# Will this change to a Trainium2 kernel pass its check?

The kernel runs 3 model parts in a row (tinystar, lstm, stablelm) on the 8 cores of one Trainium2 chip. It is written with Tile and Bass and kept as a source tree under src/, which a build step joins into one file. The check builds it, runs it in the instruction-level simulator with the race detector on, and compares the outputs with a reference. The source before the change passes.

## The change

~~~diff
--- a/src/duet.py
+++ b/src/duet.py
@@ -1,5 +1,6 @@
 from src.common import norm
 from src.common.order import Section
+from src.common.types import Act
 from src.lstm import cell, project, start, steps
 from src.stablelm import attend, heads, load, output
 class Duet:
@@ -65,39 +66,50 @@
             if n == 3:
                 norm.power(lanes, c, sl, self.exchange.cc.last_trigger)
         with Section(lanes, "last_rows") as s:
+            s.act.mark(lanes.nc.scalar.activation(c.spark[:], c.minus_half[:], Act.Exp))
+            s.done(s.act, c.spark, c.minus_half)
             heads.spread(s, self.arena, self.c, self.sl)
             self.stream.pump(s, len(self.stream.loads) - self.stream.sent)
-            self.keys.turn(s, 32 - self.keys.next)
             self.project(3)(s)
         outputs.rows(self.exchange, ls, 3)
         outputs.store_tokens()
         outputs.store_rows()
-        with Section(lanes, "decode") as s:
-            d = attend.Decode(s, arena, c, sl)
-            d.prepare()
-            for g in range(4):
-                d.scores(g)
-            for g in range(4):
-                d.rows(g)
-                d.top(g)
-                if g:
-                    d.spread(g - 1)
-                d.weigh(g)
-            d.spread(3)
-            for g in range(3):
-                d.mix(g)
-            d.new_weights(0)
-            d.take(0)
-            d.take(1)
-            d.finish(0)
-            d.mix(3)
-            d.new_weights(1)
-            d.take(2)
-            d.take(3)
-            d.finish(1)
+        self.decode()
         for half in range(2):
             self.exchange.gather(sl.mixall[half][:].rearrange("p r u b -> p r (u b)"), sl.mixt[half][:].rearrange("p u b -> p (u b)"))
         for half in range(2):
             output.run(lanes, arena, c, sl, half)
         self.exchange.gather(sl.y2all[:], sl.y2[:])
+    def decode(self):
+        with Section(self.lanes, "decode") as s:
+            d = attend.Decode(s, self.arena, self.c, self.sl)
+            weights = lambda g: (d.rows(g), d.top(g), d.weigh(g))
+            d.prepare()
+            d.scores(0)
+            d.scores(1)
+            weights(0)
+            self.keys.turn(s, 24 - self.keys.next)
+            weights(1)
+            d.spread(0)
+            d.scores(2)
+            self.keys.turn(s, 4)
+            d.spread(1)
+            weights(2)
+            self.keys.turn(s, 4)
+            d.scores(3)
+            d.mix(0)
+            weights(3)
+            d.spread(2)
+            d.mix(1)
+            d.spread(3)
+            d.mix(2)
+            d.new_weights(0)
+            d.new_weights(1)
+            d.take(0)
+            d.take(1)
+            d.finish(0)
+            d.mix(3)
+            d.take(2)
+            d.take(3)
+            d.finish(1)
 
--- a/src/stablelm/attend.py
+++ b/src/stablelm/attend.py
@@ -61,9 +61,11 @@
         s.dve.wait_self()
         src = p.back[:, g, :].rearrange("p (r s b) -> p r s b", r=2, s=2)
         out = p.px[g][:].rearrange("p r (h s) b -> p h r s b", s=2)
-        for h, (lane, do) in enumerate(((s.act, nc.scalar.copy), (s.dve, nc.vector.tensor_copy)) * 2):
+        for h in range(HEADS):
+            lane, do = (s.dve, nc.vector.tensor_copy) if h == 1 else (s.act, nc.scalar.copy)
             rows = slice(h * PER, (h + 1) * PER)
-            lane.wait(s.dve, s.dve.n if lane is s.act and h == 0 else 0)
+            if h == 0:
+                lane.wait(s.dve, s.dve.n)
             n = lane.mark(do(out[rows, h], src[rows]))
             self.spreads.setdefault(g, {})[lane] = n
         s.done(s.act, p.turned, p.stat, p.weights, p.back, p.px[g])
~~~

## Review

The diff moves key turns into the decode section, splits spreading between engines differently, and adds an early activation. The question here is how src/duet.py orders the sections around the change.

~~~text
$ cat -n src/duet.py | sed -n '1,80p'
1	from src.common import norm
2	from src.common.order import Section
3	from src.lstm import cell, project, start, steps
4	from src.stablelm import attend, heads, load, output
5	class Duet:
6	    def __init__(self, lanes, arena, c, ls, sl, keys, stream, exchange):
7	        self.lanes, self.arena, self.c, self.ls, self.sl, self.stream, self.exchange = lanes, arena, c, ls, sl, stream, exchange
8	        self.keys = keys
9	        self.own = [lanes.dma(f"own{i}") for i in range(5)]
10	    def turn(self, n):
11	        return lambda s: self.keys.turn(s, n)
12	    def pump(self, n):
13	        return lambda s: self.stream.pump(s, n)
14	    def drive(self, i, quarters, step=(0, 1)):
15	        return lambda s: cell.drive(s, self.arena, self.c, self.ls, i, quarters, step)
16	    def second_drive(self, s):
17	        s.pe.wait(s.dve, s.dve.n)
18	        self.drive(0, range(4), (1,))(s)
19	    def by_step(self, n):
20	        return lambda s: s.give(("inputs", n // 2), s.dve, cell.by_step(s, s.dve, self.ls, n // 2, n % 2))
21	    def own_inputs(self, i):
22	        def piece(s):
23	            s.sp.wait(s.dve, s.dve.n)
24	            project.own_columns(s, self.c, self.ls, i, self.own[i])
25	        return piece
26	    def project(self, i):
27	        return lambda s: project.pair(s, self.arena, self.c, self.ls, i, 7)
28	    def first_rows(self, s):
29	        project.first_rows(s, self.arena, self.c, self.ls, 6)
30	    def statistics(self, s):
31	        heads.statistics(s, self.sl)
32	        load.own_input(s, self.c, self.sl, self.own[4])
33	    def turned(self, s):
34	        heads.turned(s, self.arena, self.c, self.sl)
35	    def qkv(self, part):
36	        return lambda s: heads.project(s, self.arena, self.c, self.sl, part)
37	    def rotate(self, s):
38	        heads.rotate(s, self.sl)
39	    def pieces(self):
40	        low, high = (0, 1), (2, 3)
41	        return (
42	            (self.pump(2), self.second_drive, self.own_inputs(0), self.by_step(2), self.by_step(3), self.drive(1, low)),
43	            (self.pump(2), self.own_inputs(1), self.drive(1, high), self.turn(3)),
44	            (self.pump(2), self.project(0), self.first_rows, self.by_step(4), self.by_step(5), self.drive(2, low)),
45	            (self.pump(2), self.own_inputs(2), self.drive(2, high), self.statistics, self.turn(3)),
46	            (self.pump(2), self.by_step(6), self.by_step(7), self.drive(3, low), self.turned),
47	            (self.pump(2), self.own_inputs(3), self.drive(3, high), self.qkv(0)),
48	            (self.pump(2), self.project(1), self.qkv(1)),
49	            (self.pump(2), self.project(2), self.qkv(2), self.rotate),
50	        )
51	    def sends(self):
52	        ls, sl, gather = self.ls, self.sl, self.exchange.gather
53	        inputs = lambda n: lambda: start.send_inputs(ls, self.exchange, n)
54	        rows = lambda i: lambda: self.outputs.rows(self.exchange, ls, i)
55	        tokens = lambda: self.outputs.tokens(self.exchange, ls)
56	        return ((inputs(4),), (inputs(5),), (lambda: gather(sl.x[:], ls.first[:]), inputs(6)), (inputs(7),), (rows(0),), (), (rows(1),),
57	                (rows(2), tokens))
58	    def run(self, x, outputs):
59	        self.outputs = outputs
60	        lanes, arena, c, ls, sl = self.lanes, self.arena, self.c, self.ls, self.sl
61	        start.turned(lanes, arena, c, ls, x, self.exchange)
62	        start.start_state(lanes, arena, c, ls)
63	        for n, (pieces, sends) in enumerate(zip(self.pieces(), self.sends())):
64	            steps.run(lanes, arena, c, ls, n, self.exchange, self.turn(5), pieces, sends)
65	            if n == 3:
66	                norm.power(lanes, c, sl, self.exchange.cc.last_trigger)
67	        with Section(lanes, "last_rows") as s:
68	            heads.spread(s, self.arena, self.c, self.sl)
69	            self.stream.pump(s, len(self.stream.loads) - self.stream.sent)
70	            self.keys.turn(s, 32 - self.keys.next)
71	            self.project(3)(s)
72	        outputs.rows(self.exchange, ls, 3)
73	        outputs.store_tokens()
74	        outputs.store_rows()
75	        with Section(lanes, "decode") as s:
76	            d = attend.Decode(s, arena, c, sl)
77	            d.prepare()
78	            for g in range(4):
79	                d.scores(g)
80	            for g in range(4):
~~~

The diff changes the spread function of src/stablelm/attend.py and reorders the calls to it. The question here is which tiles the Decode methods in lines 1 to 80 read and write, and with what waits.

~~~text
$ cat -n src/stablelm/attend.py | sed -n '1,80p'
1	from src.common.types import P, Act, Alu, Axis
2	from src.stablelm.config import CHUNK, E, GROUPS, HEADS, OWN, PER, SCALE
3	from src.stablelm.heads import regroup
4	class Decode:
5	    def __init__(self, s, arena, c, p):
6	        self.s, self.nc, self.arena, self.c, self.p = s, s.lanes.nc, arena, c, p
7	        self.scored, self.turned, self.weighed, self.spreads, self.mixed, self.taken = ({} for _ in range(6))
8	    def prepare(self):
9	        s, p = self.s, self.p
10	        for px in p.px:
11	            s.dve.mark(self.nc.vector.memset(px[:], 0.0))
12	        s.done(s.dve, *p.px)
13	    def scores(self, g):
14	        s, nc, p = self.s, self.nc, self.p
15	        ps = self.arena.bank(g)
16	        for b in range(g * PER, (g + 1) * PER):
17	            keys = p.keys[b // CHUNK]
18	            for pair in range(2):
19	                at = (2 * (b % PER) + pair) * 8
20	                last = nc.tensor.matmul(ps[:, at:at + 8], lhsT=keys[:, b % CHUNK, pair * P:(pair + 1) * P], rhs=p.qx[:, :, b],
21	                                        start=at == 0, stop=at == 504, skip_group_check=True)
22	        self.scored[g] = s.pe.mark(last)
23	        s.done(s.pe, p.qx, self.arena.pairs[g // 2], *p.keys[2 * g:2 * g + 2])
24	    def rows(self, g):
25	        s, nc, p = self.s, self.nc, self.p
26	        src = self.arena.bank(g).rearrange("p (b r h s) -> p h r s b", r=2, h=HEADS, s=2)
27	        out = p.quarters[:, g, :].rearrange("p (r s b) -> p r s b", r=2, s=2)
28	        for h, (lane, do) in enumerate(((s.act, nc.scalar.copy), (s.dve, nc.vector.tensor_copy)) * 2):
29	            rows = slice(h * PER, (h + 1) * PER)
30	            lane.wait(s.pe, self.scored[g])
31	            lane.mark(do(out[rows], src[rows, h]))
32	            s.done(lane, p.quarters, self.arena.pairs[g // 2])
33	        s.dve.wait(s.act, s.act.n)
34	        s.dve.wait_self()
35	        s.dve.mark(nc.vector.transpose(p.turned[:, g, :], p.quarters[:, g, :]))
36	    def top(self, g):
37	        s, nc, p = self.s, self.nc, self.p
38	        base = p.stat[:, 1, g:g + 1]
39	        s.dve.wait_self()
40	        s.dve.mark(nc.vector.reduce_max(base, p.turned[:, g, :], axis=Axis.X))
41	        s.dve.wait_self()
42	        self.turned[g] = s.dve.mark(nc.vector.tensor_scalar(base, base, p.stat[:, 0, g:g + 1], -SCALE, Alu.max, Alu.mult))
43	    def weigh(self, g):
44	        s, nc, p = self.s, self.nc, self.p
45	        col = lambda i: p.stat[:, i, g:g + 1]
46	        s.act.wait(s.dve, self.turned[g])
47	        s.act.mark(nc.scalar.activation(p.weights[:, g, :], p.turned[:, g, :], Act.Exp, bias=col(1), scale=SCALE, accum_out=col(3)))
48	        self.weighed[g] = s.act.mark(nc.scalar.activation(col(2), col(0), Act.Exp, bias=col(1), scale=SCALE))
49	    def spread(self, g):
50	        s, nc, p = self.s, self.nc, self.p
51	        col = lambda i: p.stat[:, i, g:g + 1]
52	        s.dve.wait(s.act, self.weighed[g])
53	        s.dve.mark(nc.vector.tensor_tensor(col(4), col(3), col(2), Alu.add))
54	        s.dve.wait_self()
55	        s.dve.mark(nc.vector.reciprocal(col(4), col(4)))
56	        s.dve.wait_self()
57	        s.dve.mark(nc.vector.tensor_scalar(p.weights[:, g, :], p.weights[:, g, :], col(4), None, Alu.mult))
58	        s.dve.mark(nc.vector.tensor_tensor(col(5), col(2), col(4), Alu.mult))
59	        s.dve.wait_self()
60	        s.dve.mark(nc.vector.transpose(p.back[:, g, :], p.weights[:, g, :]))
61	        s.dve.wait_self()
62	        src = p.back[:, g, :].rearrange("p (r s b) -> p r s b", r=2, s=2)
63	        out = p.px[g][:].rearrange("p r (h s) b -> p h r s b", s=2)
64	        for h, (lane, do) in enumerate(((s.act, nc.scalar.copy), (s.dve, nc.vector.tensor_copy)) * 2):
65	            rows = slice(h * PER, (h + 1) * PER)
66	            lane.wait(s.dve, s.dve.n if lane is s.act and h == 0 else 0)
67	            n = lane.mark(do(out[rows, h], src[rows]))
68	            self.spreads.setdefault(g, {})[lane] = n
69	        s.done(s.act, p.turned, p.stat, p.weights, p.back, p.px[g])
70	        s.done(s.dve, p.turned, p.stat, p.weights, p.back, p.px[g])
71	    def mix(self, g):
72	        s, nc, p = self.s, self.nc, self.p
73	        s.claim(s.pe, 4 + g)
74	        for lane, n in self.spreads[g].items():
75	            s.pe.wait(lane, n)
76	        ps = self.arena.bank(4 + g)[:, 0:8 * PER]
77	        for b in range(g * PER, (g + 1) * PER):
78	            values, at = p.values[b // CHUNK], b % PER * 8
79	            s.arrived(s.pe, values)
80	            for pair in range(2):
~~~

Those lines show that Decode.scores in src/stablelm/attend.py (lines 13 to 23) reads p.keys and writes arena.bank(g) with no wait of its own, and that mix claims 4 + g. The diff places keys.turn between scores and spreads of the decode section. The question here is where the keys class and the other users of keys lie in src/.

~~~text
$ grep -rnE 'keys|Keys' src
src/duet.py:6:    def __init__(self, lanes, arena, c, ls, sl, keys, stream, exchange):
src/duet.py:8:        self.keys = keys
src/duet.py:11:        return lambda s: self.keys.turn(s, n)
src/duet.py:70:            self.keys.turn(s, 32 - self.keys.next)
src/tinystar/layers.py:3:def run(lanes, arena, c, p, stream, exchange, ins, between, before_last, keys):
src/tinystar/layers.py:6:        project.run(lanes, arena, c, p, l, keys)
src/tinystar/layers.py:17:        ffn.run(lanes, arena, c, p, l, keys, stream, ((1, 8), (1, 12))[l])
src/tinystar/project.py:24:def keys_values(s, arena, p, l, tiles):
src/tinystar/project.py:60:        keys_values(s, arena, p, l, tiles)
src/tinystar/attend.py:13:    def keys(self):
src/tinystar/attend.py:36:        keys = p.kvall[self.l][:].rearrange("p r (j i) -> p j r i", i=16)
src/tinystar/attend.py:41:            nc.tensor.matmul(out[:, 0:tiles * P], lhsT=lhs, rhs=keys[:, b:b + tiles], start=True, stop=not last)
src/tinystar/attend.py:146:                a.keys()
src/schedule.py:12:from src.stablelm.keys import Keys
src/schedule.py:20:    halves = stablelm_load.cache(sl.keys, ins["stablelm_k_past"], 2)
src/schedule.py:21:    keys = [halves[i:i + 2] for i in range(0, len(halves), 2)]
src/schedule.py:30:    return [*first, wkv, *keys[0], w_q1, w_o1, *keys[1], *second[3:9], w_back, w_in, *keys[2], *keys[3], *second[9:], *keys[4], *start,
src/schedule.py:31:            *(half for pair in keys[5:] for half in pair), *values, w_o]
src/schedule.py:40:    keys = Keys(lanes, arena, c, sl)
src/schedule.py:50:        tinystar.run(lanes, arena, c, ts, stream, exchange, ins, between, before_last, keys)
src/schedule.py:51:        Duet(lanes, arena, c, ls, sl, keys, stream, exchange).run(ts.x, outputs)
src/common/arena.py:9:    "keys": (96 * KB + 47616, 64 * KB),
src/common/order.py:30:        self.lanes, self.name, self.keys, self.credits, self.arrivals = lanes, name, {}, {}, {}
src/common/order.py:38:        self.guard = self.lanes.tc.tile_critical(name=self.name, done=self.keys)
src/common/order.py:63:                self.keys.setdefault((lane.sem, min(n, lane.n)), []).extend(t[:] for t in tensors)
src/common/order.py:66:                    self.keys.setdefault((lane.sem, lane.n), []).extend(t[:] for t in self.ends.get(lane, {}).values())
src/build.py:68:        self.imports = list(dict.fromkeys([m for m, _, _ in self.names.values()] + list(self.modules.values())))
src/stablelm/plan.py:18:        keys = arena.region("keys")
src/stablelm/plan.py:19:        self.keys = [keys.take(f"sl_k{i}", [P, CHUNK, RUN], BF16) for i in range(BATCH // CHUNK)]
src/stablelm/attend.py:17:            keys = p.keys[b // CHUNK]
src/stablelm/attend.py:20:                last = nc.tensor.matmul(ps[:, at:at + 8], lhsT=keys[:, b % CHUNK, pair * P:(pair + 1) * P], rhs=p.qx[:, :, b],
src/stablelm/attend.py:23:        s.done(s.pe, p.qx, self.arena.pairs[g // 2], *p.keys[2 * g:2 * g + 2])
src/stablelm/keys.py:4:class Keys:
src/stablelm/keys.py:14:            tensor = self.p.keys[q * BLOCK // CHUNK]
~~~

The lines of src/stablelm/attend.py use Section with wait, mark, done, claim and arrived, and src/duet.py imports Section from src/common/order.py. The question here is what those methods wait for and how a section begins and ends.

~~~text
$ cat -n src/common/order.py | sed -n '1,80p'
1	class Lane:
2	    def __init__(self, engine, sem):
3	        self.engine, self.sem, self.n, self.seen = engine, sem, 0, {}
4	    def mark(self, inst, by=1):
5	        inst.then_inc(self.sem, by)
6	        self.n += by
7	        return self.n
8	    def wait(self, other, n):
9	        if n > self.seen.get(other, 0):
10	            self.engine.wait_ge(other.sem, n)
11	            self.seen[other] = n
12	    def wait_self(self):
13	        self.wait(self, self.n)
14	class Lanes:
15	    def __init__(self, tc):
16	        nc = tc.nc
17	        self.tc, self.nc = tc, nc
18	        self.pe = Lane(nc.tensor, tc.alloc_semaphore("lane_pe"))
19	        self.act = Lane(nc.scalar, tc.alloc_semaphore("lane_act"))
20	        self.dve = Lane(nc.vector, tc.alloc_semaphore("lane_dve"))
21	        self.pool = Lane(nc.gpsimd, tc.alloc_semaphore("lane_pool"))
22	        self.sp = Lane(nc.sync, None)
23	        self.dmas = []
24	    def dma(self, name):
25	        lane = Lane(None, self.tc.alloc_semaphore(name))
26	        self.dmas.append(lane)
27	        return lane
28	class Section:
29	    def __init__(self, lanes, name):
30	        self.lanes, self.name, self.keys, self.credits, self.arrivals = lanes, name, {}, {}, {}
31	        self.ends, self.hands = {}, []
32	        self.pe, self.act, self.dve, self.pool, self.sp = lanes.pe, lanes.act, lanes.dve, lanes.pool, lanes.sp
33	    def _all(self):
34	        return [self.pe, self.act, self.dve, self.pool, self.sp, *self.lanes.dmas]
35	    def __enter__(self):
36	        for lane in self._all():
37	            lane.n, lane.seen = 0, {}
38	        self.guard = self.lanes.tc.tile_critical(name=self.name, done=self.keys)
39	        self.guard.__enter__()
40	        return self
41	    def done(self, lane, *tensors):
42	        self.ends.setdefault(lane, {}).update((t.name, t) for t in tensors)
43	    def hand(self, lane, *tensors, skip=0):
44	        self.hands.append((lane, lane.n + skip, tensors))
45	    def give(self, what, lane, n=None):
46	        self.credits.setdefault(what, []).append((lane, lane.n if n is None else n))
47	    def claim(self, lane, *what):
48	        for one in what:
49	            for other, n in self.credits.pop(one, ()):
50	                lane.wait(other, n)
51	    def arrived(self, lane, tensor):
52	        for dma, n in self.arrivals.get(tensor.name, ()):
53	            lane.wait(dma, n)
54	    def load(self, lane, out, in_, *tensors, engine=None, run=None):
55	        cap = {"max_dma_last_dim": run} if run else {}
56	        n = lane.mark((engine or self.lanes.nc.sync).dma_start(out=out, in_=in_, **cap), 16)
57	        if tensors:
58	            self.done(lane, *tensors)
59	        return n
60	    def __exit__(self, *args):
61	        if args[0] is None:
62	            for lane, n, tensors in self.hands:
63	                self.keys.setdefault((lane.sem, min(n, lane.n)), []).extend(t[:] for t in tensors)
64	            for lane in self._all():
65	                if lane.n:
66	                    self.keys.setdefault((lane.sem, lane.n), []).extend(t[:] for t in self.ends.get(lane, {}).values())
67	        return self.guard.__exit__(*args)
~~~

The search placed Keys in src/stablelm/keys.py (line 4) and its key tensors at line 14. The question here is which banks, engines and claims each turn uses.

~~~text
$ cat -n src/stablelm/keys.py | sed -n '1,50p'
1	from src.common.types import P
2	from src.stablelm.config import CHUNK
3	BLOCK = 4
4	class Keys:
5	    def __init__(self, lanes, arena, c, p):
6	        self.nc, self.arena, self.c, self.p = lanes.nc, arena, c, p
7	        self.next, self.section, self.copied = 0, None, {}
8	    def turn(self, s, n, lanes=None):
9	        if self.section is not s:
10	            self.section, self.copied = s, {}
11	        nc, lanes = self.nc, lanes or (s.dve, s.act)
12	        for q in range(self.next, self.next + n):
13	            at, ps = q * BLOCK % CHUNK, self.arena.bank16(4 + q % 2)
14	            tensor = self.p.keys[q * BLOCK // CHUNK]
15	            block = tensor[:, at:at + BLOCK, :].rearrange("p b n -> p (b n)")
16	            lane = lanes[q % len(lanes)]
17	            s.arrived(s.pe, tensor)
18	            s.claim(s.pe, 4 + q % 2)
19	            if q - 2 in self.copied:
20	                s.pe.wait(*self.copied[q - 2])
21	            for i in range(8):
22	                last = nc.tensor.transpose(ps[:, i * P:(i + 1) * P], block[:, i * P:(i + 1) * P], self.c.ident[:])
23	            k = s.pe.mark(last)
24	            lane.wait(s.pe, k)
25	            self.copied[q] = (lane, lane.mark((nc.scalar.copy if lane is s.act else nc.vector.tensor_copy)(block, ps)))
26	            s.give(4 + q % 2, *self.copied[q])
27	            s.done(s.pe, tensor, self.c.ident, self.arena.pairs[2])
28	            s.done(lane, tensor, self.arena.pairs[2])
29	        self.next += n
~~~

Of the key copies, Keys.turn lets PE wait for copied[q - 2] alone (beside arrivals and bank credits, lines 17 and 18), and scores has no wait or claim, so hazard A is scores(2) or scores(3) reading the last two turned blocks uncopied. Hazard B is banks 4 and 5 shared by turns and mix; C is a negative turn count; D is the spread's engines. For C: where is keys.turn or turn used?

~~~text
$ grep -rnE 'keys\.turn|keys\.next|turn\(|spark|minus_half|BATCH =|CHUNK =|PER =|GROUPS|BATCH, ' src
src/duet.py:10:    def turn(self, n):
src/duet.py:11:        return lambda s: self.keys.turn(s, n)
src/duet.py:43:            (self.pump(2), self.own_inputs(1), self.drive(1, high), self.turn(3)),
src/duet.py:45:            (self.pump(2), self.own_inputs(2), self.drive(2, high), self.statistics, self.turn(3)),
src/duet.py:64:            steps.run(lanes, arena, c, ls, n, self.exchange, self.turn(5), pieces, sends)
src/duet.py:70:            self.keys.turn(s, 32 - self.keys.next)
src/tinystar/config.py:9:GROUPS, PER = 3, 4
src/tinystar/project.py:12:        n = norm.turn(s, c, 6 + h, ps, [p.xn[:, k::KT] for k in range(3 * h, 3 * h + 3)], ready)
src/tinystar/project.py:57:            cached.turn(s, 3, (s.act,))
src/tinystar/project.py:64:            cached.turn(s, 4)
src/tinystar/plan.py:3:from src.tinystar.config import B_Q, D, E, FFN, GROUPS, JT, KT, LAYERS, VECTORS
src/tinystar/plan.py:15:        self.qt = act.take("ts_qt", [P, GROUPS, 512], BF16)
src/tinystar/ffn.py:59:            cached.turn(s, 3, (s.act,))
src/tinystar/attend.py:4:from src.tinystar.config import E, GROUPS, JT, PER, ROWS, upper
src/tinystar/attend.py:11:        self.order = [(g, m) for g in range(GROUPS) for m in PASS]
src/tinystar/attend.py:65:    def turn(self, g, j):
src/tinystar/attend.py:148:        for g in range(GROUPS):
src/tinystar/attend.py:150:                a.turn(g, j)
src/tinystar/attend.py:158:                if j < 4 and g + 1 < GROUPS:
src/tinystar/attend.py:161:                if j == 5 and g + 1 < GROUPS:
src/tinystar/attend.py:164:        a.invert(GROUPS - 1)
src/tinystar/attend.py:166:        a.divide(GROUPS - 1)
src/common/norm.py:16:        lanes.nc.gpsimd.tensor_tensor(p.rstd[:], p.rstd[:], c.minus_half[:], Alu.pow)
src/common/norm.py:19:def turn(s, c, bank, ps, tiles, ready):
src/common/consts.py:11:        self.minus_half = region.take("minus_half", [P, 1], F32)
src/common/consts.py:16:        self.spark = region.take("spark", [P, 1], F32)
src/common/consts.py:26:            n = s.dve.mark(nc.vector.memset(self.minus_half[:], -0.5))
src/common/consts.py:28:            s.act.mark(nc.scalar.activation(self.spark[:], self.minus_half[:], Act.Exp))
src/common/consts.py:29:            s.done(s.act, self.spark, self.minus_half)
src/common/consts.py:33:            s.done(s.dve, self.ident, self.ones, self.minus_half, ident32)
src/common/exchange.py:1:from src.common.types import GROUPS
src/common/exchange.py:5:        self.open = tc.collective(replica_groups=GROUPS, shared_outs=buffers, sems=sems)
src/common/types.py:6:GROUPS = [list(range(CORES))]
src/lstm/config.py:4:FIRST_I, PER = 32, 12
src/stablelm/config.py:1:BATCH, D, HEADS, E, PAST = 128, 2048, 4, 64, 128
src/stablelm/config.py:6:GROUPS, PER = 4, 32
src/stablelm/config.py:7:CHUNK = 16
src/stablelm/plan.py:2:from src.stablelm.config import BATCH, CHUNK, GROUPS, HALF, HEADS, KT, OWN, PER, ROT, RUN
src/stablelm/plan.py:15:        self.quarter = const.take("sl_quarter", [P, GROUPS], F32)
src/stablelm/plan.py:27:        self.stat = early.take("sl_stat", [P, 8, GROUPS], F32)
(54 lines in all)
~~~

Hazard C needs the count of turns before decode, and src/duet.py line 64 passes turn(5) into steps.run. The question here is how often steps.run in src/lstm/steps.py calls that argument; the file name is taken from the import of steps from src.lstm.

~~~text
$ cat -n src/lstm/steps.py | sed -n '1,70p'
1	from src.common.order import Section
2	from src.lstm import cell
3	def run(lanes, arena, c, p, n, exchange, wait, pieces, after):
4	    i, t = divmod(n, 2)
5	    with Section(lanes, f"step{n}") as s:
6	        if n == 0:
7	            state = p.h0t
8	            first, ready = cell.back(s, arena, p, 0, 0, state)
9	            wait(s)
10	            ready, _ = (cell.by_step(s, s.dve, p, 0, k) for k in range(2))
11	            s.pe.wait(s.dve, ready)
12	            cell.drive(s, arena, c, p, 0, range(4), (0,))
13	            first = ready = s.pe.n
14	            s.done(s.pe, state)
15	        else:
16	            state = p.state[(n - 1) // 2]
17	            first, ready = cell.back(s, arena, p, i, t, state[:, (n - 1) % 2])
18	            s.hand(s.pe, state)
19	        cell.advance(s, arena, p, i, t, ready)
20	        s.sp.wait(s.pe, first)
21	        for piece in pieces:
22	            piece(s)
23	    exchange.gather(p.state[i][:, t], p.send[t][:])
24	    for piece in after:
25	        piece()
~~~

Steps.run shows wait(s), the turn(5) argument, running at n == 0 (lines 6 to 9), so src/duet.py adds 5 plus 3 plus 3. For hazard C the question here is under which conditions src/tinystar/project.py calls cached.turn at lines 57 and 64.

~~~text
$ cat -n src/tinystar/project.py | sed -n '42,75p'
42	            lane.wait(s.pe, ready)
43	            if half:
44	                lane.mark(nc.vector.tensor_scalar(dst, src, SCALE, bias, Alu.mult, Alu.add))
45	            else:
46	                lane.mark(nc.scalar.activation(dst, src, Act.Identity, bias=bias, scale=SCALE))
47	            s.give(2 + n, lane)
48	            s.done(lane, arena.pairs[1 + n // 2])
49	    p.slots.free(s, w)
50	    s.done(s.pe, p.ht, *arena.pairs[1:])
51	    s.done(s.dve, p.qt, p.vec[l])
52	    s.done(s.act, p.qt, p.vec[l])
53	def run(lanes, arena, c, p, l, cached):
54	    norm.power(lanes, c, p)
55	    with Section(lanes, f"project{l}") as s:
56	        if l:
57	            cached.turn(s, 3, (s.act,))
58	        tiles = normed(s, arena, c, p, l, G_A, B_A)
59	        s.done(s.dve, p.mv, p.xn, *p.x)
60	        keys_values(s, arena, p, l, tiles)
61	        s.done(s.pe, p.xn, c.ident)
62	        queries(s, arena, p, l, p.slots.take(), tiles)
63	        if l:
64	            cached.turn(s, 4)
65	        s.done(s.dve, p.ht, p.rstd)
66	        s.done(s.act, p.ht)
~~~

The same search placed another cached.turn in src/tinystar/ffn.py at line 59. For hazard C the question here is how many times that line is reached for each layer.

~~~text
$ cat -n src/tinystar/ffn.py | sed -n '25,75p'
25	        s.claim(s.pe, bank)
26	        if g >= 4:
27	            s.pe.wait(s.act, groups[g - 4])
28	        for i in range(4):
29	            t = 4 * g + i
30	            w = weights[t // 6][:, :, t % 6::6]
31	            for k in range(KT):
32	                s.pe.wait(*tiles[k])
33	                last = nc.tensor.matmul(arena.bank(bank)[:, i * P:(i + 1) * P], lhsT=w[:, k, :], rhs=p.ht[:, k, :], start=k == 0, stop=k == KT - 1)
34	            if i == 3 or t % 6 == 5:
35	                n = s.pe.mark(last)
36	            if t % 6 == 5:
37	                p.slots.free(s, weights[t // 6])
38	        s.act.wait(s.pe, n)
39	        for i in range(4):
40	            t = 4 * g + i
41	            n = s.act.mark(nc.scalar.activation(p.hid[:, t, :], arena.bank(bank)[:, i * P:(i + 1) * P], Act.Gelu_apprx_tanh,
42	                                                bias=p.vec[l][:, B_UP + t:B_UP + t + 1]))
43	        groups.append(n)
44	    return groups
45	def run(lanes, arena, c, p, l, cached, stream, loads):
46	    pairs = arena.pairs
47	    with Section(lanes, f"out{l}") as s:
48	        w_o = p.slots.take()
49	        residual(s, arena, c, p, l, p.mix, [w_o], 0, lambda k: None)
50	        warm(s, arena, 0, c.ident[:], w_o[:, 0, 0:512], 0 if l else 7)
51	        p.slots.free(s, w_o)
52	        stream.pump(s, loads[0])
53	        norm.finish_stats(s, p, EPS)
54	        s.done(s.pe, p.mix, p.rows[l], c.ones, pairs[1], *(() if l else (c.ident,)))
55	        s.done(s.dve, pairs[1], *p.x)
56	    norm.power(lanes, c, p)
57	    with Section(lanes, f"ffn{l}") as s:
58	        if l:
59	            cached.turn(s, 3, (s.act,))
60	        tiles = normed(s, arena, c, p, l, G_M, B_M)
61	        s.done(s.dve, p.mv, p.xn)
62	        ups = [p.slots.take() for _ in range(4)]
63	        groups = up(s, arena, p, l, ups, tiles)
64	        s.done(s.pe, p.ht, p.xn, pairs[0], pairs[2], pairs[3])
65	        s.done(s.act, p.ht, p.hid, p.vec[l], pairs[0], pairs[2], pairs[3])
66	        stream.pump(s, loads[1])
67	        downs = [p.slots.take() for _ in range(4)]
68	        residual(s, arena, c, p, l, p.hid, downs, D, lambda k: s.pe.wait(s.act, groups[k // 4]))
69	        p.slots.free(s, *downs)
70	        s.done(s.pe, p.hid, p.rows[l], pairs[1], c.ident, c.ones)
71	        norm.finish_stats(s, p, EPS)
72	        s.done(s.dve, p.ht, p.vec[l], pairs[1], pairs[3], *p.x)
~~~

Hazard A needs the rule for SBUF accesses from different engines inside a critical body. The question here is which pages of docs/ speak of races and of tile_critical.

~~~text
$ grep -rnE 'tile_critical|race detector|data race|happens.before' docs
(library or docs, not printed)
~~~

The printed lines give 3 + 4 + 3 turns in layer 1 (project.py 57 and 64, ffn.py 59) and 5 + 3 + 3 in duet.py, so keys.next is 21 at decode and hazard C leaves a turn of 3. For A, docs/trainium-docs/programming-models/02-tile.md line 118 was pointed to; the question is what Tile orders inside and around a critical body.

~~~text
$ cat -n docs/trainium-docs/programming-models/02-tile.md | sed -n '112,160p'
(library or docs, not printed)
~~~

For hazard C the turn counts rest on which cached.turn lines run. The question here is whether LAYERS gives one or more layers with l nonzero and whether cached appears at further lines in src/tinystar.

~~~text
$ grep -rnE 'cached|LAYERS' src/tinystar
src/tinystar/layers.py:2:from src.tinystar.config import E, LAYERS
src/tinystar/layers.py:5:    for l in range(LAYERS):
src/tinystar/config.py:1:LAYERS = 2
src/tinystar/start.py:5:from src.tinystar.config import E, EPS, HALF, LAYERS, NEG, ROWS
src/tinystar/start.py:35:    tokens, vectors = lanes.dma("tokens"), [lanes.dma(f"vectors{l}") for l in range(LAYERS)]
src/tinystar/project.py:53:def run(lanes, arena, c, p, l, cached):
src/tinystar/project.py:57:            cached.turn(s, 3, (s.act,))
src/tinystar/project.py:64:            cached.turn(s, 4)
src/tinystar/plan.py:3:from src.tinystar.config import B_Q, D, E, FFN, GROUPS, JT, KT, LAYERS, VECTORS
src/tinystar/plan.py:36:        self.rows = [const.take(f"ts_rows{l}", [1, 2 * D], BF16) for l in range(LAYERS)]
src/tinystar/plan.py:37:        self.vrows = [const.take(f"ts_vrows{l}", [VECTORS - B_Q, P], BF16) for l in range(LAYERS)]
src/tinystar/plan.py:38:        self.vec16 = [const.take(f"ts_vec16{l}", [P, B_Q], BF16) for l in range(LAYERS)]
src/tinystar/plan.py:39:        self.vec = [const.take(f"ts_vec{l}", [P, VECTORS], F32) for l in range(LAYERS)]
src/tinystar/ffn.py:45:def run(lanes, arena, c, p, l, cached, stream, loads):
src/tinystar/ffn.py:59:            cached.turn(s, 3, (s.act,))
~~~

The Tile page (line 118) showed that ordering the instructions of one critical body against each other is left to the kernel; LAYERS is 2, confirming 21 turns. The question is whether the check reports the unordered key reads.

## Verdict

1. The change moves the last key turns from last_rows into decode, between scores, and reorders spread, mix and new_weights.
2. A, before: the decode section began after the turns, and p.keys was listed as done (keys.py 27-28), so Tile ordered scores after the copies at the section edge. Within one body, Tile does not order its instructions against each other.
3. C: turns before decode are 3 + 4 + 3 (tinystar, l = 1) plus 5 + 3 + 3 (duet.py), or 21; 24 - 21 = 3 is positive. Closed.
4. A, now: PE transposes q = 21, 22, 23 and, of their copies, waits only for copied[21] (keys.py 19-20). weights(1) and spread(0) add no PE wait. scores(2) has none of its own (attend.py 13-23) and reads keys[4] and keys[5]; q = 22 and 23 are copied into keys[5] by DVE and ACT. The same holds for q = 30 and 31 before scores(3). Fires.
5. B: mix claims 4 + g (line 73), which takes the turns' credits. Closed.
6. D: ACT waits for DVE at h = 0; spreads keeps both lanes' last counts. Closed.
7. A weighs most: data race.

Forecast: data race.

## The check

~~~text
tile_stack_tinystar_lstm_stablelm.py: 34 modules, 1550 lines
E   concourse.bass_interp.WorkerRaceCondition: Worker process crashed during simulation: 1 (exit code 1), 2 (exit code 1), 3 (exit code 1), 4 (exit code 1), 5 (exit code 1), 6 (exit code 1), 7 (exit code 1), 8 (exit code 1)
E   Worker 1 raised bass_rust.RaceCondition: Single-core race (core 0)
E   READ(timed_kernel/sl_k5_196) without proper synchronization with prior op WRITE(timed_kernel/sl_k5_196) which is DVE instruction #266, but this READ is only synchronized with DVE instructions through #265.
E   Prior Instruction I-3411 : DVE TensorCopy wait:S[lane_pe]>=259 out=[dt.bfloat16@timed_kernel/sl_k5_196_set+2048:[[4096, 128], [1, 1024]]] in=[dt.bfloat16@banks45_set:[[2048, 128], [1, 1024]]]  update:S[lane_dve]++1 layer=timed_kernel
E   Current Instruction I-3499 :  PE Matmult out=[dt.float32@banks23_set+384:[[1024, 128], [1, 8]]] in=[dt.bfloat16@timed_kernel/sl_qx_216_set+88:[[1024, 128], [128, 8]], dt.bfloat16@timed_kernel/sl_k5_196_set+2048:[[4096, 128], [1, 128]]] start_tensor_calc=False stop_tensor_calc=False tile_size=(128, 128) tile_position=(0, 0)  layer=timed_kernel
E   Prior WRITE AP: PhysicalAccessPattern(ap=[[4096, 128], [1, 1024]], offset=2048, dtype=dt.bfloat16, dynamic_ap_info=None, memref='timed_kernel/sl_k5_196', memsetref='timed_kernel/sl_k5_196_set', shape_register=None, bass_ap=None)
E   Current READ AP: PhysicalAccessPattern(ap=[[4096, 128], [1, 128]], offset=2048, dtype=dt.bfloat16, dynamic_ap_info=None, memref='timed_kernel/sl_k5_196', memsetref='timed_kernel/sl_k5_196_set', shape_register=None, bass_ap=None)
E   Shadow view of prior WRITE:2056
E   Shadow view of current READ:2046
E   Prior Instruction Traceback:
E     File "test_sim_stack_tinystar_lstm_stablelm.py", line 1161, in test_tile_stack_tinystar_lstm_stablelm
E       _rtest()
E     File "test_sim_stack_tinystar_lstm_stablelm.py", line 867, in test_tile_stack_tinystar_lstm_stablelm
E       _ret = tile_stack_tinystar_lstm_stablelm_kernel(tc, ins, outs)
E     File "src/main.py:9, in tile_stack_tinystar_lstm_stablelm_kernel
E       schedule__run(tc, ins, outs)
E     File "src/schedule.py:51, in schedule__run
E       duet__Duet(lanes, arena, c, ls, sl, keys, stream, exchange).run(ts.x, outputs)
E     File "src/duet.py:77, in run
E       self.decode()
E     File "src/duet.py:91, in decode
E       self.keys.turn(s, 24 - self.keys.next)
E     File "src/stablelm/keys.py:25, in turn
E       self.copied[q] = (lane, lane.mark((nc.scalar.copy if lane is s.act else nc.vector.tensor_copy)(block, ps)))
E   Current Instruction Traceback:
E     File "test_sim_stack_tinystar_lstm_stablelm.py", line 1161, in test_tile_stack_tinystar_lstm_stablelm
E       _rtest()
E     File "test_sim_stack_tinystar_lstm_stablelm.py", line 867, in test_tile_stack_tinystar_lstm_stablelm
E       _ret = tile_stack_tinystar_lstm_stablelm_kernel(tc, ins, outs)
E     File "src/main.py:9, in tile_stack_tinystar_lstm_stablelm_kernel
E       schedule__run(tc, ins, outs)
E     File "src/schedule.py:51, in schedule__run
E       duet__Duet(lanes, arena, c, ls, sl, keys, stream, exchange).run(ts.x, outputs)
E     File "src/duet.py:77, in run
E       self.decode()
E     File "src/duet.py:94, in decode
E       d.scores(2)
E     File "src/stablelm/attend.py:20, in scores
E       last = nc.tensor.matmul(ps[:, at:at + 8], lhsT=keys[:, b % stablelm_config__CHUNK, pair * common_types__P:(pair + 1) * common_types__P], rhs=p.qx[:, :, b],
E   caused by RuntimeError: in instruction I-3499: OpDebugInfo(OpDebugInfoData { op_name: None, tensorizer_id: None, filename: Some("tile_stack_tinystar_lstm_stablelm.py"), lineno: Some(549), bass_funcname: Some("stablelm_attend__Decode.scores"), kernel_name: Some("test_tile_stack_tinystar_lstm_stablelm:timed_kernel"), 
E   (The other workers' errors are in this exception's `raised`, and on stderr.)
1 failed
~~~

## Finding the cause

The check answered the question: it reports a DVE write to sl_k5 at offset 2048, raised in keys.turn at duet.py line 91, against a PE read in scores(2) at line 94. DVE was synchronized only through #265, with #266 needed. Does a credit from each key copy, claimed by scores for each key tensor, order these reads and those of scores(3), and does the rest of the changed order pass?

The message names sl_k5: DVE TensorCopy I-3411 from keys.py line 25 writes element offset 2048, and PE Matmult I-3499 from attend.py line 20 reads it. RUN is 4096 / 16 = 256 elements per sequence of sl_k5, so the offset is the block of sequences 8 to 11, which is q = 22. The change calls keys.turn at duet.py line 91 inside decode; of the copies there, PE waits for copied[q - 2] only, so after q = 23 it knows the copy of q = 21 and neither that of 22 nor of 23. The calls of duet.py between that turn and scores(2) at line 94 add no PE wait. Before, the section edge ordered the copies ahead of scores. scores(3) has the same gap for q = 30 and 31. The patch gives one credit per copy and lets scores claim them for each key tensor.

~~~diff
--- a/src/stablelm/attend.py
+++ b/src/stablelm/attend.py
@@ -15,6 +15,7 @@
         ps = self.arena.bank(g)
         for b in range(g * PER, (g + 1) * PER):
             keys = p.keys[b // CHUNK]
+            s.claim(s.pe, ("turned", keys.name))
             for pair in range(2):
                 at = (2 * (b % PER) + pair) * 8
                 last = nc.tensor.matmul(ps[:, at:at + 8], lhsT=keys[:, b % CHUNK, pair * P:(pair + 1) * P], rhs=p.qx[:, :, b],
--- a/src/stablelm/keys.py
+++ b/src/stablelm/keys.py
@@ -24,6 +24,7 @@
             lane.wait(s.pe, k)
             self.copied[q] = (lane, lane.mark((nc.scalar.copy if lane is s.act else nc.vector.tensor_copy)(block, ps)))
             s.give(4 + q % 2, *self.copied[q])
+            s.give(("turned", tensor.name), *self.copied[q])
             s.done(s.pe, tensor, self.c.ident, self.arena.pairs[2])
             s.done(lane, tensor, self.arena.pairs[2])
         self.next += n
~~~

The check likely passes: PE now waits for the DVE and ACT copies of each key tensor before scores(2) and scores(3) read it, while the turns stay inside decode. No wait can block, since each claims a count already issued earlier in program order.

~~~text
tile_stack_tinystar_lstm_stablelm.py: 34 modules, 1552 lines
Relative error of output 0 in the simulator: 4.693e-03
Relative error of output 1 in the simulator: 4.977e-03
Relative error of output 2 in the simulator: 6.113e-03
1 passed
~~~

The fix was run again with one part left out at a time (lines of the changed kernel):
- src/stablelm/attend.py:18: needed; without it: E   concourse.bass_interp.WorkerRaceCondition: Worker process crashed during simulation: 1 (exit code 1), 2 (exit code 1), 3 (exit code 1), 4 (exit code 1), 5 (exit code 1), 6 (exit code 1), 7 (exit c
- src/stablelm/keys.py:27: needed; without it: E   concourse.bass_interp.WorkerRaceCondition: Worker process crashed during simulation: 1 (exit code 1), 2 (exit code 1), 3 (exit code 1), 4 (exit code 1), 5 (exit code 1), 6 (exit code 1), 7 (exit c

## Why

The change moves the last key turns into decode, where Decode.scores (src/stablelm/attend.py) reads the key tiles without a wait of its own. In src/stablelm/keys.py PE waits in turn q for copied[q-2], so after turn 23 it had waited for neither copy 22 nor 23. The check reported a RaceCondition: the PE read of sl_k5 in scores(2) was synchronized with DVE through #265, but the write was DVE #266. With a credit given per copy and claimed in scores, the check passed; leaving out either line brought back a WorkerRaceCondition. The runs do not isolate copy 23, nor scores(3) with copies 30 and 31. In these runs, scores held where the copies lay in earlier sections or were claimed by credit, and failed where one in its own section was covered by no PE wait.

Read before the verdict: src/duet.py:1-80, src/stablelm/attend.py:1-80, src/common/order.py:1-80, src/stablelm/keys.py:1-50, src/lstm/steps.py:1-70, src/tinystar/project.py:42-75, src/tinystar/ffn.py:25-75, docs/trainium-docs/programming-models/02-tile.md:112-160.
